# Will this change to a Trainium2 kernel pass its check?

The kernel runs 3 model parts in a row (bitnet, griffin, tinyllama) on the 8 cores of one Trainium2 chip. It is written with Tile and Bass and kept as a source tree under src/, which a build step joins into one file. The check builds it, runs it in the instruction-level simulator with the race detector on, and compares the outputs with a reference. The source before the change passes.

## The change

~~~diff
--- a/src/bitnet/down.py
+++ b/src/bitnet/down.py
@@ -1,29 +1,34 @@
-from src.bitnet.blocks import halves, hid_landing, mine, parts, size, tail_landing
+from src.bitnet.blocks import hid_landing, mine, parts, size, tail_landing
 from src.bitnet.config import FF_BLOCKS, TOKENS
 from src.common.dims import ALU, CORES, P
 from src.common.matmul import Turns, accumulate
-def group(k, g, ready=lambda: None):
+def pieces(k, g, ready=lambda: None):
     nc, ar, n = k.nc, k.ar, size(g)
     x2, y = parts(ar.sb("b_x2"), g), parts(ar.sb("b_y"), g)
     hid, tail = hid_landing(k, g), tail_landing(k, g)
-    h, ht = ar.sb("b_hidh")[:, :, :, halves(g)], ar.sb("b_hidth")[:, :, halves(g)]
     inner = [slice(i * n, (i + 1) * n) for i in range(FF_BLOCKS)]
-    for i, at in enumerate(inner):
-        nc.vector.tensor_copy(h[:, i], hid[:, :, at][:, :, mine(k, n)])
-    nc.vector.tensor_copy(ht, tail[:, :, mine(k, n)])
-    for j in range(3):
-        if j == 2:
-            pairs = [(ar.sb("b_wdx")[:, r, i, :], h[:, i, r, :]) for i in range(FF_BLOCKS) for r in range(CORES)]
-            pairs += [(ar.sb("b_wdtx")[:, r, :], ht[:, r, :]) for r in range(CORES)]
-        else:
-            cols = slice(j * P, j * P + P)
-            pairs = [(ar.sb("b_wd")[:, r, i, cols], hid[:, r, at]) for i, at in enumerate(inner) for r in range(CORES)]
-            pairs += [(ar.sb("b_wdt")[:, r, cols], tail[:, r, :]) for r in range(CORES)]
+    def halved():
+        h, ht = ar.sb(f"b_hidh{g}"), ar.sb(f"b_hidth{g}")
+        for i, at in enumerate(inner):
+            nc.vector.tensor_copy(h[:, i], hid[:, :, at][:, :, mine(k, n)])
+        nc.vector.tensor_copy(ht[:], tail[:, :, mine(k, n)])
+        out = [(ar.sb("b_wdx")[:, r, i, :], h[:, i, r, :]) for i in range(FF_BLOCKS) for r in range(CORES)]
+        return out + [(ar.sb("b_wdtx")[:, r, :], ht[:, r, :]) for r in range(CORES)]
+    def full(j):
+        cols = slice(j * P, j * P + P)
+        out = [(ar.sb("b_wd")[:, r, i, cols], hid[:, r, at]) for i, at in enumerate(inner) for r in range(CORES)]
+        return out + [(ar.sb("b_wdt")[:, r, cols], tail[:, r, :]) for r in range(CORES)]
+    def block(j):
+        pairs = halved() if j == 2 else full(j)
         ps = ar.bank("b_down", j, (P, n if j < 2 else n // 2), k.f32)
         accumulate(nc, ps[:], pairs)
         nc.vector.tensor_tensor(y[j], ps[:], x2[j], ALU.add)
         if j == 1:
             ready()
+    return [lambda j=j: block(j) for j in range(3)]
+def group(k, g, ready=lambda: None):
+    for piece in pieces(k, g, ready):
+        piece()
 def rows(k):
     ar = k.ar
     turns = Turns(k.nc, ar, "b_rows")
--- a/src/bitnet/plan.py
+++ b/src/bitnet/plan.py
@@ -1,7 +1,7 @@
 from src.bitnet.config import CHUNKS, D, FF_BLOCKS, FF_OWN, FF_TAIL, HALF_T, KV_OWN, OWN, PIECES, RUN, T, TOKENS
 from src.common.arena import Item
 from src.common.dims import BF, CORES, F32, P
-from src.common.stages import B_ATTN, B_DOWN, B_IN, B_KV, B_OUT, B_Q, B_UP, G_OUT, LOAD, T_OUT
+from src.common.stages import B_ATTN, B_DOWN, B_IN, B_KV, B_OUT, B_Q, B_UP, G_GATE, G_OUT, LOAD, T_OUT
 ITEMS = [
     *(Item(f"b_x{b}_{i}", (m, s.stop - s.start), BF, LOAD, B_IN) for b, (_, m) in enumerate(TOKENS) for i, s in enumerate(PIECES)),
     Item("b_junk", (P, 3, D), BF, B_IN, B_IN),
@@ -26,14 +26,14 @@
     Item("b_wqx", (P, CHUNKS, P), BF, LOAD, B_ATTN),
     Item("b_wo", (P, CHUNKS, 256), BF, LOAD, B_OUT),
     Item("b_wox", (P, CHUNKS, P), BF, LOAD, B_OUT),
-    Item("b_wgu0", (P, 8, 2 * FF_OWN), BF, LOAD, B_UP),
-    Item("b_wgu1", (P, 8, 2 * FF_OWN), BF, LOAD, B_UP),
-    Item("b_wgu2", (P, 4, 2 * FF_OWN), BF, LOAD, B_UP),
-    Item("b_wgut", (P, CHUNKS, P), BF, B_ATTN, B_UP),
-    Item("b_wd", (P, CORES, FF_BLOCKS, 256), BF, B_Q, B_DOWN),
-    Item("b_wdx", (P, CORES, FF_BLOCKS, P), BF, B_OUT, B_DOWN),
-    Item("b_wdt", (FF_TAIL, CORES, 256), BF, B_Q, B_DOWN),
-    Item("b_wdtx", (FF_TAIL, CORES, P), BF, B_OUT, B_DOWN),
+    Item("b_wgu0", (P, 8, 2 * FF_OWN), BF, LOAD, G_GATE),
+    Item("b_wgu1", (P, 8, 2 * FF_OWN), BF, LOAD, G_GATE),
+    Item("b_wgu2", (P, 4, 2 * FF_OWN), BF, LOAD, G_GATE),
+    Item("b_wgut", (P, CHUNKS, P), BF, B_ATTN, G_GATE),
+    Item("b_wd", (P, CORES, FF_BLOCKS, 256), BF, B_Q, G_OUT),
+    Item("b_wdx", (P, CORES, FF_BLOCKS, P), BF, B_OUT, G_OUT),
+    Item("b_wdt", (FF_TAIL, CORES, 256), BF, B_Q, G_OUT),
+    Item("b_wdtx", (FF_TAIL, CORES, P), BF, B_OUT, G_OUT),
     Item("b_krot", (P, 3, 2, P), BF, B_Q, B_Q),
     Item("b_ktmp", (P, 3, 4, 2, 64), BF, B_Q, B_Q),
     Item("b_kT", (P, 2, T), BF, B_Q, B_ATTN),
@@ -46,16 +46,16 @@
     Item("b_soft", (P, 4), F32, B_ATTN, B_ATTN, 6),
     Item("b_mix", (P, OWN), BF, B_ATTN, B_OUT),
     Item("b_mixh", (P, CHUNKS, HALF_T), BF, B_OUT, B_OUT),
-    Item("b_hidh", (P, FF_BLOCKS, CORES, HALF_T), BF, B_UP, B_DOWN),
-    Item("b_hidth", (FF_TAIL, CORES, HALF_T), BF, B_UP, B_DOWN),
-    Item("b_x2", (P, OWN), F32, B_OUT, B_DOWN),
+    *(Item(f"b_hidh{g}", (P, FF_BLOCKS, CORES, n // 2), BF, B_DOWN, G_OUT if g == 2 else B_DOWN) for g, (_, n) in enumerate(TOKENS)),
+    *(Item(f"b_hidth{g}", (FF_TAIL, CORES, n // 2), BF, B_DOWN, G_OUT if g == 2 else B_DOWN) for g, (_, n) in enumerate(TOKENS)),
+    Item("b_x2", (P, OWN), F32, B_OUT, G_OUT),
     Item("b_x2g", (P, OWN), BF, B_OUT, B_UP),
     Item("b_sq", (P, OWN), BF, B_OUT, B_UP),
     Item("b_part", (1, T), F32, B_OUT, B_UP),
-    *(Item(f"b_rstd2_{g}", (P, n), F32, B_UP, B_UP) for g, (_, n) in enumerate(TOKENS)),
-    Item("b_act", (P, 3, P), F32, B_UP, B_UP, 3),
-    *(Item(f"b_hid{g}", (P, FF_BLOCKS * n), BF, B_UP, B_DOWN) for g, (_, n) in enumerate(TOKENS)),
-    *(Item(f"b_hidt{g}", (FF_TAIL, n), BF, B_UP, B_DOWN) for g, (_, n) in enumerate(TOKENS)),
+    *(Item(f"b_rstd2_{g}", (P, n), F32, B_UP, G_GATE if g == 2 else B_UP) for g, (_, n) in enumerate(TOKENS)),
+    Item("b_act", (P, 3, P), F32, B_UP, G_GATE, 3),
+    *(Item(f"b_hid{g}", (P, FF_BLOCKS * n), BF, B_UP, G_OUT if g == 2 else B_DOWN) for g, (_, n) in enumerate(TOKENS)),
+    *(Item(f"b_hidt{g}", (FF_TAIL, n), BF, B_UP, G_OUT if g == 2 else B_DOWN) for g, (_, n) in enumerate(TOKENS)),
     Item("b_y", (P, OWN), BF, B_UP, G_OUT),
     Item("b_yrow", (P, 3, 256), BF, B_DOWN, T_OUT),
     Item("b_yrowx", (64, 3, P), BF, B_DOWN, T_OUT),
--- a/src/bitnet/up.py
+++ b/src/bitnet/up.py
@@ -20,28 +20,33 @@
     for i in range(2):
         src = k.ar.sb(f"b_wgu{part}")[:, :, i * FF_OWN + FF_BLOCKS * P : (i + 1) * FF_OWN]
         k.nc.vector.tensor_copy(k.ar.sb("b_wgut")[:, chunks, 64 * i : 64 * i + FF_TAIL], src)
-def group(k, g, between=lambda: None):
-    nc, ar, n, held = k.nc, k.ar, size(g), None
+def pieces(k, g, between=lambda: None):
+    nc, ar, n, held = k.nc, k.ar, size(g), {}
     acts = moving(x2_landing(k, g), g)
-    for j in range(FF_BLOCKS):
-        ps = [ar.bank("b_up", 2 * (FF_BLOCKS * g + j) + i, (P, n), k.f32) for i in range(2)]
+    def block(j):
+        ps = held[j] = [ar.bank("b_up", 2 * (FF_BLOCKS * g + j) + i, (P, n), k.f32) for i in range(2)]
         for i in range(2):
             accumulate(nc, ps[i][:], [(weight(k, c, i * FF_OWN + j * P), a) for c, a in acts])
             if (j, i) == (0, 0):
                 between()
         if j == 0:
             rstd_sum(k, g)
-            held = ps
-            continue
+            return
         if j == 1:
             rstd_spread(k, g)
-            leave(k, g, 0, held)
+            leave(k, g, 0, held[0])
         leave(k, g, j, ps)
-    k.marks[f"hid_{g}"] = k.ex.gather(hid_landing(k, g), ar.sb(f"b_hid{g}")[:])
-    ps, tail = ar.bank("b_tail", 0, (P, n), k.f32), ar.sb(f"b_hidt{g}")
-    accumulate(nc, ps[:], [(ar.sb("b_wgut")[:, c, :], a) for c, a in acts])
-    square_relu(k, g, tail, tail[:], ps, ps, FF_TAIL, 64)
-    k.ex.gather(tail_landing(k, g), tail[:])
+        if j == FF_BLOCKS - 1:
+            k.marks[f"hid_{g}"] = k.ex.gather(hid_landing(k, g), ar.sb(f"b_hid{g}")[:])
+    def tail():
+        ps, out = ar.bank("b_tail", 0, (P, n), k.f32), ar.sb(f"b_hidt{g}")
+        accumulate(nc, ps[:], [(ar.sb("b_wgut")[:, c, :], a) for c, a in acts])
+        square_relu(k, g, out, out[:], ps, ps, FF_TAIL, 64)
+        k.ex.gather(tail_landing(k, g), out[:])
+    return [lambda j=j: block(j) for j in range(FF_BLOCKS)] + [tail]
+def group(k, g, between=lambda: None):
+    for piece in pieces(k, g, between):
+        piece()
 def leave(k, g, j, ps):
     hid = k.ar.sb(f"b_hid{g}")
     square_relu(k, g, hid, hid[:, j * size(g) : (j + 1) * size(g)], ps[0], ps[1], P)
--- a/src/griffin/down.py
+++ b/src/griffin/down.py
@@ -3,7 +3,7 @@
 from src.griffin.config import FF_BLOCKS, OWN_H, T, TH, slot, tokens
 from src.griffin.up import hidden
 def landing(k, h):
-    return k.ex.view("ex_a", OWN_H, 4096 + h * CORES * OWN_H)
+    return k.ex.view("ex_a", OWN_H, h * CORES * OWN_H)
 def project(k, h):
     nc, ar = k.nc, k.ar
     hid, mine = ar.sb(f"g_hid{h}"), ar.sb(f"g_part{h}")
--- a/src/griffin/gates.py
+++ b/src/griffin/gates.py
@@ -1,6 +1,8 @@
-from src.common.dims import ACT, ALU
-from src.griffin.config import OWN, TH, slot, tokens
-from src.griffin.proj import landed, sums
+from src.common.dims import ACT, ALU, CORES
+from src.griffin.config import OWN_H, TH, slot, tokens
+from src.griffin.proj import landed, sums, u_landing
+def landing(k, h):
+    return k.ex.view("ex_a", OWN_H, h * CORES * OWN_H)
 def run(k, h):
     ar, got = k.ar, {}
     tiles = [ar.next("g_gate") for _ in range(2)]
@@ -9,7 +11,7 @@
         if i % 2:
             gates(k, h, i // 2, tiles[i // 2], got[i - 1], ps)
     blocks = [(ar.sb(w), j) for j in range(2) for w in ("g_wr", "g_wi")]
-    sums(k, f"g_gates{h}", blocks, landed(k.ex.view("ex_b", OWN, 4096), h), leave)
+    sums(k, f"g_gates{h}", blocks, landed(u_landing(k, h)), leave)
     for j in range(2):
         k.nc.scalar.activation(tiles[j][:, 3, :], tiles[j][:, 3, :], ACT.Sqrt, bias=1.0)
         scan(k, h, j, tiles[j])
@@ -34,5 +36,5 @@
     mine = ar.sb("g_mix")[:, slot(h)]
     nc.vector.tensor_tensor(mine[:, j * TH : (j + 1) * TH], trail[:, tokens(h)], ar.sb("g_side")[:, j, tokens(h)], ALU.mult)
     if j == 1:
-        k.marks[f"g_{h}"] = k.ex.gather(k.ex.view("ex_a", OWN)[:, :, slot(h)], mine)
+        k.marks[f"g_{h}"] = k.ex.gather(landing(k, h), mine)
 
--- a/src/griffin/out.py
+++ b/src/griffin/out.py
@@ -1,7 +1,8 @@
 from src.bitnet.blocks import parts
 from src.common import norms
 from src.common.dims import ACT, ALU
-from src.griffin.config import D, EPS, OWN, TH, slot, tokens
+from src.griffin import enter, gates
+from src.griffin.config import D, EPS, TH, slot, tokens
 from src.griffin.proj import landed, sums
 def run(k, h):
     nc, ar = k.nc, k.ar
@@ -13,10 +14,10 @@
         nc.vector.scalar_tensor_tensor(x2, ps[:], k.cols.col("g_b_o", j), y[j], ALU.add, ALU.add)
         nc.vector.tensor_scalar(mine[:, at], x2, k.cols.col("g_g_m", j), None, ALU.mult)
         if j == 1:
-            k.marks[f"x2b_{h}"] = k.ex.gather(k.ex.view("ex_b", OWN)[:, :, slot(h)], mine)
+            k.marks[f"x2b_{h}"] = k.ex.gather(enter.landing(k, h), mine)
         nc.scalar.activation(sq[j], x2, ACT.Square)
     blocks = [(ar.sb("g_wo"), j) for j in range(2)]
-    sums(k, f"g_out{h}", blocks, landed(k.ex.view("ex_a", OWN), h), leave)
+    sums(k, f"g_out{h}", blocks, landed(gates.landing(k, h)), leave)
     part = ar.sb("g_part")[:, tokens(h)]
     norms.partial_sums(nc, ar, part, sq, "g_stat")
     k.ex.stack(ar.sb("ex_p0")[:, tokens(h)], part)
--- a/src/griffin/plan.py
+++ b/src/griffin/plan.py
@@ -8,22 +8,22 @@
     Item("g_wr", (P, CHUNKS, 256), BF, B_UP, G_GATE),
     Item("g_wi", (P, CHUNKS, 256), BF, B_UP, G_GATE),
     Item("g_wo", (P, CHUNKS, 256), BF, B_UP, G_OUT),
-    Item("g_wg", (P, CHUNKS, FF_OWN), BF, B_DOWN, G_UP),
+    Item("g_wg", (P, CHUNKS, FF_OWN), BF, G_OUT, G_UP),
     Item("g_wm", (P, CHUNKS, FF_OWN), BF, B_DOWN, G_UP),
-    Item("g_wd", (P, FF_BLOCKS, D), BF, B_DOWN, G_DOWN),
+    Item("g_wd", (P, FF_BLOCKS, D), BF, G_OUT, G_DOWN),
     Item("g_col", (P, 32), F32, B_UP, G_DOWN),
     Item("g_xg", (P, OWN), BF, B_UP, G_PROJ),
     Item("g_sq", (P, OWN), BF, B_UP, G_OUT),
     Item("g_part", (1, 2 * T), F32, B_UP, G_UP),
-    Item("g_rstd", (P, T), F32, B_DOWN, G_PROJ),
+    Item("g_rstd", (P, T), F32, G_PROJ, G_PROJ),
     Item("g_rstd0", (P, TH), F32, G_UP, G_UP),
     Item("g_rstd1", (P, TH), F32, G_UP, G_UP),
     Item("g_diag", (P, TAPS, 2, P), BF, B_UP, G_PROJ),
     Item("g_pad", (P, 2, T + TAPS - 1), BF, B_UP, G_PROJ),
-    Item("g_tmp", (P, TH), F32, B_DOWN, G_UP, 8),
-    Item("g_side", (P, 2, T), F32, B_DOWN, G_GATE),
-    Item("g_u", (P, 2, T), F32, B_DOWN, G_GATE),
-    Item("g_ub", (P, OWN), BF, B_DOWN, G_GATE),
+    Item("g_tmp", (P, TH), F32, G_PROJ, G_UP, 8),
+    Item("g_side", (P, 2, T), F32, G_PROJ, G_GATE),
+    Item("g_u", (P, 2, T), F32, G_PROJ, G_GATE),
+    Item("g_ub", (P, OWN), BF, G_PROJ, G_GATE),
     Item("g_gate", (P, 6, TH), F32, G_GATE, G_GATE, 4),
     Item("g_trail", (P, 2, T), F32, G_GATE, G_GATE),
     Item("g_mix", (P, OWN), BF, G_GATE, G_OUT),
--- a/src/griffin/proj.py
+++ b/src/griffin/proj.py
@@ -1,9 +1,11 @@
-from src.common.dims import ACT, ALU, P
+from src.common.dims import ACT, ALU, CORES, P
 from src.common.matmul import Sum
-from src.griffin.config import CHUNKS, OWN, TAPS, TH, slot, tokens
+from src.griffin.config import CHUNKS, OWN_H, TAPS, TH, slot, tokens
 from src.griffin.enter import landing, rstd_spread, rstd_sum
-def landed(every, h):
-    return [every[:, c // 2, slot(h)][:, (c % 2) * TH : (c % 2 + 1) * TH] for c in range(CHUNKS)]
+def landed(every):
+    return [every[:, c // 2, (c % 2) * TH : (c % 2 + 1) * TH] for c in range(CHUNKS)]
+def u_landing(k, h):
+    return k.ex.view("ex_b", OWN_H, (2 + h) * CORES * OWN_H)
 def block(w, j, acts):
     return [(w[:, c, j * P : j * P + P], a) for c, a in enumerate(acts)]
 def sums(k, banks, blocks, acts, leave, first=0):
@@ -12,10 +14,9 @@
         Sum(k.nc, ps[:], len(acts)).add(block(w, j, acts))
         leave(i, ps)
 def run(k, h):
-    ar, every, ps = k.ar, landing(k, h), []
-    acts = [every[:, c // 2, (c % 2) * TH : (c % 2 + 1) * TH] for c in range(CHUNKS)]
+    ar, ps = k.ar, []
     steps = [lambda: None, lambda: rstd_sum(k, h), lambda: rstd_spread(k, h), lambda: None]
-    sums(k, f"g_proj{h}", [(ar.sb(w), j) for w in ("g_wu", "g_wy") for j in range(2)], acts, lambda i, p: (ps.append(p), steps[i]()))
+    sums(k, f"g_proj{h}", [(ar.sb(w), j) for w in ("g_wu", "g_wy") for j in range(2)], landed(landing(k, h)), lambda i, p: (ps.append(p), steps[i]()))
     for j in range(2):
         u(k, h, j, ps[j])
     for j in range(2):
@@ -42,7 +43,7 @@
         pad = ar.sb("g_pad")[:, j, :]
         Sum(nc, ps[:, j, :], TAPS).add([(ar.sb("g_diag")[:, i, j, :], pad[:, h * TH + i : h * TH + i + TH]) for i in range(TAPS)])
     nc.scalar.copy(mine, ps[:].rearrange("p j t -> p (j t)"))
-    k.marks[f"u_{h}"] = k.ex.gather(k.ex.view("ex_b", OWN, 4096)[:, :, slot(h)], mine)
+    k.marks[f"u_{h}"] = k.ex.gather(u_landing(k, h), mine)
     nc.vector.tensor_copy(ar.sb("g_u")[:, :, at], ps[:])
 def zero_pad(k):
     k.nc.gpsimd.memset(k.ar.sb("g_pad")[:, :, : TAPS - 1], 0.0)
--- a/src/griffin/up.py
+++ b/src/griffin/up.py
@@ -1,12 +1,13 @@
 from src.common.dims import ACT, ALU
-from src.griffin.config import FF_BLOCKS, OWN, TH
+from src.griffin import enter
+from src.griffin.config import FF_BLOCKS, TH
 from src.griffin.out import rstd_spread, rstd_sum
 from src.griffin.proj import landed, sums
 def hidden(j):
     return slice(j * TH, (j + 1) * TH)
 def run(k, h):
     ar, held = k.ar, []
-    acts = landed(k.ex.view("ex_b", OWN), h)
+    acts = landed(enter.landing(k, h))
     for j in range(FF_BLOCKS):
         sums(k, f"g_up{h}", [(ar.sb(w), j) for w in ("g_wg", "g_wm")], acts, lambda i, ps: held.append(ps), 2 * j)
         if j == 0:
--- a/src/schedule.py
+++ b/src/schedule.py
@@ -1,6 +1,7 @@
 from src.bitnet import attend, down, load, norm_in, out, qkv, up
 from src.common import consts
 from src.common.dims import ACT
+from src.common.weave import Weave
 from src.griffin import down as g_down
 from src.griffin import enter, gates, proj, rates
 from src.griffin import load as g_load
@@ -76,22 +77,28 @@
     tables_of_all(k)
     k.stream.run("g_wu", "g_wy", "g_wr", "g_wi", "g_wo")
     up.group(k, 1)
-    up.group(k, 2)
-    k.stream.run("g_wm", "g_wg")
+    weave = Weave()
+    weave.add(up.pieces(k, 2))
+    k.stream.run("g_wm")
     for h in range(2):
         down.group(k, h, lambda: enter.ready(k, h))
         enter.squares(k, h)
+        weave.fill(h == 0)
     k.nc.scalar.preload_act_table(ACT.Gelu_apprx_tanh)
-def griffin(k):
+    return weave
+def griffin(k, weave):
     proj.run(k, 0)
-    down.group(k, 2)
+    weave.fill(2)
     proj.run(k, 1)
     k.nc.scalar.preload_act_table(ACT.Exp)
-    for h in range(2):
-        gates.run(k, h)
-    k.stream.run("g_wd", after="g_1")
+    gates.run(k, 0)
+    weave.fill(1)
+    gates.run(k, 1)
+    k.stream.run("g_wg", "g_wd", after="g_1")
+    weave.add(down.pieces(k, 2))
     for h in range(2):
         g_out.run(k, h)
+        weave.fill(2)
     k.stream.run("t_k", "t_wk1", "t_wv", "t_wq", "t_v", after="x2b_1")
     down.rows(k)
     for h in range(2):
@@ -120,7 +127,6 @@
     t_out.finish(k)
 def run(k):
     with k.tc.manual_schedule():
-        bitnet(k)
-        griffin(k)
+        griffin(k, bitnet(k))
         tinyllama(k)
 
~~~

## Review

The change imports src/common/weave.py. How does Weave order the added pieces, and what do add and fill do with their arguments?

~~~text
$ cat -n src/common/weave.py | sed -n '1,16p'
1	class Weave:
2	    def __init__(self):
3	        self.todo = []
4	    def add(self, pieces):
5	        self.todo += pieces
6	    def fill(self, n=1):
7	        for piece in self.todo[:n]:
8	            piece()
9	        self.todo = self.todo[n:]
10	    def rest(self):
11	        self.fill(len(self.todo))
12	def in_steps(steps, n):
13	    for t in range(n + len(steps) - 1):
14	        for s, step in enumerate(steps):
15	            if 0 <= t - s < n:
16	                step(t - s)
~~~

weave.fill calls pieces in order and skips silently when none remain. At which offsets of the exchange buffers do hid_landing, tail_landing and x2_landing in src/bitnet/blocks.py lie for each group?

~~~text
$ cat -n src/bitnet/blocks.py | sed -n '1,45p'
1	from concourse import bass
2	from src.bitnet.config import FF_BLOCKS, FF_TAIL, KV_OWN, TOKENS
3	from src.common.dims import CORES
4	def size(g):
5	    return TOKENS[g][1]
6	def span(g):
7	    a, n = TOKENS[g]
8	    return slice(a, a + n)
9	def halves(g):
10	    a, n = TOKENS[g]
11	    return slice(a // 2, (a + n) // 2)
12	def part(g):
13	    a, n = TOKENS[g]
14	    return slice(5 * a // 2, 5 * (a + n) // 2)
15	def inner(n):
16	    return slice(0, n), slice(n, 2 * n), slice(2 * n, 5 * n // 2)
17	def whole(k, name, g):
18	    return k.ar.sb(name)[:, part(g)]
19	def parts(own, g):
20	    return [own[:, part(g)][:, s] for s in inner(size(g))]
21	def kv_landing(k, g):
22	    name, at = (("ex_a", 7680), ("ex_b", 6400), ("ex_b", 7680))[g]
23	    return k.ex.view(name, 2 * KV_OWN, at, rows=size(g))
24	def mix_landing(k, g):
25	    return k.ex.view("ex_a", 5 * size(g) // 2, 3 * CORES * TOKENS[g][0])
26	def x2_landing(k, g):
27	    return k.ex.view("ex_b", 5 * size(g) // 2, CORES * part(g).start) if g < 2 else k.ex.view("ex_a", 5 * size(g) // 2, 7680)
28	def hid_landing(k, g):
29	    return k.ex.view("ex_a", FF_BLOCKS * size(g), FF_BLOCKS * CORES * TOKENS[g][0])
30	def tail_landing(k, g):
31	    return k.ex.view("ex_t", size(g), CORES * TOKENS[g][0], rows=FF_TAIL)
32	def moving(every, g):
33	    s = inner(size(g))
34	    full = [(2 * r + j, every[:, r, s[j]]) for j in range(2) for r in range(CORES)]
35	    return full + [(16 + q, every[:, q::4, s[2]]) for q in range(4)]
36	def mine(k, n, engine=None):
37	    return bass.ds(k.core(engine or k.nc.vector).half * (n // 2), n // 2)
38	def half_moving(k, every, g, t):
39	    n, copy = size(g), k.nc.vector.tensor_copy
40	    s = inner(n)
41	    for j in range(2):
42	        copy(t[:, j:16:2, :], every[:, :, s[j]][:, :, mine(k, n)])
43	    extra = every.rearrange("p (h q) f -> p h q f", h=2)[:, bass.ds(k.core(k.nc.vector).half, 1), :, s[2]]
44	    copy(t[:, 16:, :], extra.squeeze(1))
45	    return [(c, t[:, c, :]) for cs in (range(0, 16, 2), range(1, 16, 2), range(16, 20)) for c in cs]
~~~

ex_a is taken by mix_landing, hid_landing and x2_landing of group 2; the g_mix gather and the griffin down landing lie there too, before the change as after it. What are the sizes in src/griffin/config.py that fix these offsets?

~~~text
$ grep -rnE '^[A-Z_0-9, ]+ = |^def |^    return' src/griffin/config.py
1:T, D = 256, 2048
2:HALVES, TH = 2, 128
3:CHUNKS = D // 128
4:OWN = 2 * T
5:OWN_H = 2 * TH
6:EPS = 1e-6
7:TAPS = 4
8:RATE = 8.0
9:FF_OWN = 512
10:FF_BLOCKS = FF_OWN // 128
11:def tokens(h):
12:    return slice(h * TH, (h + 1) * TH)
13:def slot(h):
14:    return slice(h * OWN_H, (h + 1) * OWN_H)
~~~

On the bitnet side, which token groups, block counts and tail sizes does src/bitnet/config.py set for the hidden landings?

~~~text
$ grep -rnE . src/bitnet/config.py
1:T, D = 320, 2560
2:CHUNKS = D // 128
3:RUN = 4
4:PIECES = (slice(0, 1024), slice(1024, D))
5:HEAD = 128
6:TOKENS = ((0, 128), (128, 128), (256, 64))
7:HALF_T = T // 2
8:SCALE = 0.088388348
9:EPS = 1e-6
10:OWN = 2 * T + HALF_T
11:KV_OWN = 80
12:FF = 3456
13:FF_OWN = FF // 8
14:FF_BLOCKS = FF_OWN // 128
15:FF_TAIL = FF_OWN - 128 * FF_BLOCKS
16:NEXT_T, NEXT_D = 256, 2048
~~~

The config lines give hid_landing 2 as ex_a 3*8*256=6144 to 7680 and put griffin u_0 at ex_b 4096. Hazards: PSUM banks held from up block 0 over proj.run, and landings. Where is the bank plan?

~~~text
$ grep -rnE '"(b_up|b_tail|b_down|b_stat|g_stat|b_s|warm7|g_proj0|g_gates0|g_out0|g_up0|b_rows|g_conv|b_out)"|BANKS|"g_[a-z]+[01]?": ' src
src/main.py:3:from src.bitnet.plan import BANKS as b_banks
src/main.py:6:from src.common.consts import BANKS as WARM
src/main.py:12:from src.griffin.plan import BANKS as g_banks
src/main.py:16:from src.tinyllama.plan import BANKS as t_banks
src/griffin/proj.py:39:    ps = ar.bank("g_conv", h, (P, 2, TH), k.f32)
src/griffin/plan.py:39:BANKS = {
src/griffin/plan.py:40:    "g_stat": (5,), "g_conv": (5, 1), "g_proj0": (0, 1, 2, 3), "g_proj1": (4, 6, 7, 0),
src/griffin/plan.py:41:    "g_gates0": (0, 1, 6, 7), "g_gates1": (2, 3, 4, 0), "g_out0": (1, 6), "g_out1": (2, 3),
src/griffin/plan.py:42:    "g_up0": (0, 1, 2, 3), "g_up1": (4, 6, 7, 0), "g_down0": (1, 2), "g_down1": (3, 5), "g_sum": (0, 4, 6, 7), "g_rows": (4,),
src/griffin/enter.py:17:    norms.partial_sums(k.nc, ar, part, [sq[:, :TH], sq[:, TH:]], "g_stat")
src/griffin/enter.py:21:    norms.rstd_sum(k.nc, k.ar, [k.ar.sb("ex_p1")[:, tokens(h)]], k.ar.sb("g_col")[:, at : at + 1], TH, D, EPS, "g_stat")
src/griffin/enter.py:24:    norms.rstd_spread(k.nc, k.ar, k.ar.sb("g_rstd")[:, tokens(h)], k.ar.sb("g_col")[:, at : at + 1], TH, "g_stat")
src/griffin/out.py:21:    norms.partial_sums(nc, ar, part, sq, "g_stat")
src/griffin/out.py:25:    norms.rstd_sum(k.nc, k.ar, [k.ar.sb("ex_p0")[:, tokens(h)]], k.ar.sb("g_col")[:, at : at + 1], TH, D, EPS, "g_stat")
src/griffin/out.py:28:    norms.rstd_spread(k.nc, k.ar, k.ar.sb(f"g_rstd{h}"), k.ar.sb("g_col")[:, at : at + 1], TH, "g_stat")
src/schedule.py:24:    consts.warm(nc, k.ar, "warm7", 9)
src/schedule.py:26:    consts.warm(nc, k.ar, "warm7", 5)
src/schedule.py:68:    k.cols.turn("rows1", "b_s")
src/schedule.py:75:    k.cols.turn("rows", "b_s")
src/common/arena.py:5:BANKS = 8
src/common/arena.py:56:        assert k * BANK_BYTES + row_bytes(shape, dtype) <= BANKS * BANK_BYTES, shape
src/common/consts.py:5:BANKS = {"warm0": (0,), "warm4": (4,), "warm7": (7,)}
src/tinyllama/plan.py:41:BANKS = {
src/bitnet/down.py:22:        ps = ar.bank("b_down", j, (P, n if j < 2 else n // 2), k.f32)
src/bitnet/down.py:29:    turns = Turns(k.nc, ar, "b_rows")
src/bitnet/norm_in.py:10:    ps = ar.bank("b_stat", 0, (P, RUN, 8), BF)
src/bitnet/norm_in.py:39:    st, junk = k.ar.sb("b_stat"), k.ar.sb("b_junk")
src/bitnet/norm_in.py:45:    st = k.ar.sb("b_stat")
src/bitnet/norm_in.py:51:    rows = ar.bank("b_stat", 0, (P, T), k.f32)
src/bitnet/norm_in.py:52:    columns_to_rows(nc, ar, rows, ar.sb("b_stat")[:, 3:6], T)
src/bitnet/norm_in.py:60:    turns = Turns(k.nc, ar, "b_s")
src/bitnet/plan.py:19:    Item("b_stat", (P, 16), F32, LOAD, B_DOWN),
src/bitnet/plan.py:63:BANKS = {
src/bitnet/plan.py:64:    "b_x": (0, 1, 2, 3), "b_stat": (4,), "b_tables": (5, 6), "b_kv": (7, 0, 1), "b_q": (2, 3, 7),
src/bitnet/plan.py:65:    "b_s": (0, 1), "b_turn": (2, 3), "b_mix": (4,),
src/bitnet/plan.py:66:    "b_out": (6, 7, 5), "b_up": (0, 1, 2, 3, 6, 7), "b_tail": (5,), "b_down": (6, 7, 4), "b_rows": (4, 5),
src/bitnet/up.py:27:        ps = [ar.bank("b_up", 2 * (FF_BLOCKS * g + j) + i, (P, n), k.f32) for i in range(2)]
src/bitnet/up.py:41:    ps, tail = ar.bank("b_tail", 0, (P, n), k.f32), ar.sb(f"b_hidt{g}")
src/bitnet/attend.py:26:        self.s = ar.bank("b_s", self.n, (P, T), k.f32)
src/bitnet/qkv.py:10:    nc.vector.tensor_scalar(own, ps[:n], ar.sb("b_stat")[:n, 3 + g : 4 + g], None, ALU.mult)
(44 lines in all)
~~~

The plan lines are shown: b_up indices 12 and 13 over six banks give banks 0 and 1 for block 0 of group 2, and g_proj0 takes 0, 1, 2, 3. Who reads the held sums, and in which block, in src/bitnet/up.py?

~~~text
$ cat -n src/bitnet/up.py | sed -n '1,47p'
1	from src.bitnet.blocks import hid_landing, moving, size, tail_landing, x2_landing
2	from src.bitnet.out import rstd_spread, rstd_sum
3	from src.bitnet.config import CHUNKS, FF_BLOCKS, FF_OWN, FF_TAIL
4	from src.common.dims import ACT, ALU, P
5	from src.common.matmul import accumulate
6	def square_relu(k, g, tile, out, gate, up, rows, at=0):
7	    t, rstd = k.ar.next("b_act"), k.ar.sb(f"b_rstd2_{g}")
8	    a, b, c = (t[:rows, i, : size(g)] for i in range(3))
9	    def body(op):
10	        first = op("dve", lambda e: e.scalar_tensor_tensor(a, gate[:rows], 0.0, rstd[:rows], ALU.max, ALU.mult))
11	        other = op("dve", lambda e: e.tensor_tensor(b, up[at : at + rows], rstd[at : at + rows], ALU.mult))
12	        squared = op("act", lambda e: e.activation(c, a, ACT.Square), first)
13	        op("pool", lambda e: e.tensor_tensor(out, c, b, ALU.mult), other, squared)
14	    k.chain.run([t, rstd, tile, gate] + [up] * (up is not gate), body)
15	def weight(k, c, at):
16	    t = k.ar.sb(f"b_wgu{c % 2}")[:, c // 2] if c < 16 else k.ar.sb("b_wgu2")[:, c - 16]
17	    return t[:, at : at + P]
18	def pack_tails(k, part):
19	    chunks = (slice(0, 16, 2), slice(1, 16, 2), slice(16, 20))[part]
20	    for i in range(2):
21	        src = k.ar.sb(f"b_wgu{part}")[:, :, i * FF_OWN + FF_BLOCKS * P : (i + 1) * FF_OWN]
22	        k.nc.vector.tensor_copy(k.ar.sb("b_wgut")[:, chunks, 64 * i : 64 * i + FF_TAIL], src)
23	def group(k, g, between=lambda: None):
24	    nc, ar, n, held = k.nc, k.ar, size(g), None
25	    acts = moving(x2_landing(k, g), g)
26	    for j in range(FF_BLOCKS):
27	        ps = [ar.bank("b_up", 2 * (FF_BLOCKS * g + j) + i, (P, n), k.f32) for i in range(2)]
28	        for i in range(2):
29	            accumulate(nc, ps[i][:], [(weight(k, c, i * FF_OWN + j * P), a) for c, a in acts])
30	            if (j, i) == (0, 0):
31	                between()
32	        if j == 0:
33	            rstd_sum(k, g)
34	            held = ps
35	            continue
36	        if j == 1:
37	            rstd_spread(k, g)
38	            leave(k, g, 0, held)
39	        leave(k, g, j, ps)
40	    k.marks[f"hid_{g}"] = k.ex.gather(hid_landing(k, g), ar.sb(f"b_hid{g}")[:])
41	    ps, tail = ar.bank("b_tail", 0, (P, n), k.f32), ar.sb(f"b_hidt{g}")
42	    accumulate(nc, ps[:], [(ar.sb("b_wgut")[:, c, :], a) for c, a in acts])
43	    square_relu(k, g, tail, tail[:], ps, ps, FF_TAIL, 64)
44	    k.ex.gather(tail_landing(k, g), tail[:])
45	def leave(k, g, j, ps):
46	    hid = k.ar.sb(f"b_hid{g}")
47	    square_relu(k, g, hid, hid[:, j * size(g) : (j + 1) * size(g)], ps[0], ps[1], P)
~~~

In which order does src/griffin/proj.py allocate its four sums, and which engines read them before the later pieces of bitnet group 2?

~~~text
$ cat -n src/griffin/proj.py | sed -n '1,52p'
1	from src.common.dims import ACT, ALU, P
2	from src.common.matmul import Sum
3	from src.griffin.config import CHUNKS, OWN, TAPS, TH, slot, tokens
4	from src.griffin.enter import landing, rstd_spread, rstd_sum
5	def landed(every, h):
6	    return [every[:, c // 2, slot(h)][:, (c % 2) * TH : (c % 2 + 1) * TH] for c in range(CHUNKS)]
7	def block(w, j, acts):
8	    return [(w[:, c, j * P : j * P + P], a) for c, a in enumerate(acts)]
9	def sums(k, banks, blocks, acts, leave, first=0):
10	    for i, (w, j) in enumerate(blocks):
11	        ps = k.ar.bank(banks, first + i, (P, TH), k.f32)
12	        Sum(k.nc, ps[:], len(acts)).add(block(w, j, acts))
13	        leave(i, ps)
14	def run(k, h):
15	    ar, every, ps = k.ar, landing(k, h), []
16	    acts = [every[:, c // 2, (c % 2) * TH : (c % 2 + 1) * TH] for c in range(CHUNKS)]
17	    steps = [lambda: None, lambda: rstd_sum(k, h), lambda: rstd_spread(k, h), lambda: None]
18	    sums(k, f"g_proj{h}", [(ar.sb(w), j) for w in ("g_wu", "g_wy") for j in range(2)], acts, lambda i, p: (ps.append(p), steps[i]()))
19	    for j in range(2):
20	        u(k, h, j, ps[j])
21	    for j in range(2):
22	        side(k, h, j, ps[2 + j])
23	    convolve(k, h)
24	def scaled(k, h, ps):
25	    t = k.ar.next("g_tmp")
26	    k.nc.vector.tensor_tensor(t[:], ps[:], k.ar.sb("g_rstd")[:, tokens(h)], ALU.mult)
27	    return t
28	def u(k, h, j, ps):
29	    t = scaled(k, h, ps)
30	    pad = k.ar.sb("g_pad")[:, j, TAPS - 1 :]
31	    k.nc.scalar.activation(pad[:, tokens(h)], t[:], ACT.Identity, bias=k.cols.col("g_b_u", j))
32	def tap_matrices(k):
33	    for i in range(TAPS):
34	        for j in range(2):
35	            tap = k.cols.col("g_taps", 2 * i + j)
36	            k.nc.vector.tensor_scalar(k.ar.sb("g_diag")[:, i, j, :], k.ar.sb("ident")[:], tap, None, ALU.mult)
37	def convolve(k, h):
38	    nc, ar, at = k.nc, k.ar, tokens(h)
39	    ps = ar.bank("g_conv", h, (P, 2, TH), k.f32)
40	    mine = ar.sb("g_ub")[:, slot(h)]
41	    for j in range(2):
42	        pad = ar.sb("g_pad")[:, j, :]
43	        Sum(nc, ps[:, j, :], TAPS).add([(ar.sb("g_diag")[:, i, j, :], pad[:, h * TH + i : h * TH + i + TH]) for i in range(TAPS)])
44	    nc.scalar.copy(mine, ps[:].rearrange("p j t -> p (j t)"))
45	    k.marks[f"u_{h}"] = k.ex.gather(k.ex.view("ex_b", OWN, 4096)[:, :, slot(h)], mine)
46	    nc.vector.tensor_copy(ar.sb("g_u")[:, :, at], ps[:])
47	def zero_pad(k):
48	    k.nc.gpsimd.memset(k.ar.sb("g_pad")[:, :, : TAPS - 1], 0.0)
49	def side(k, h, j, ps):
50	    t = scaled(k, h, ps)
51	    out = k.ar.sb("g_side")[:, j, tokens(h)]
52	    k.nc.scalar.activation(out, t[:], ACT.Gelu_apprx_tanh, bias=k.cols.col("g_b_y", j))
~~~

up.py lines 34 and 38 hold block 0's sums until block 1; proj.py line 18 fills banks 0 to 3 first. What do the pages in docs/ say on the release of a tile, on a pool slot taken again at a fixed offset, and on deadlock?

~~~text
$ grep -rnE '[Dd]eadlock|[Rr]elease|offset=' docs
(library or docs, not printed)
~~~

The docs grep pointed to 02-tile.md line 48 (first write waits) and line 206 (deadlock). What exactly do lines 46 to 64 say?

~~~text
$ cat -n docs/trainium-docs/programming-models/02-tile.md | sed -n '44,64p'
(library or docs, not printed)
~~~

The pages say a tile's first write waits for the last use of earlier tiles on its bytes. The docs grep also pointed to 02-tile.md line 206 on slots that a later instruction of the same engine frees. What do lines 196 to 212 say of the written order under manual_schedule?

~~~text
$ cat -n docs/trainium-docs/programming-models/02-tile.md | sed -n '196,212p'
(library or docs, not printed)
~~~

The up.py lines send the readers of the held sums through k.chain.run. Can src/common/pipeline.py move those readers ahead of later written work, or does it keep the written order of each engine?

~~~text
$ cat -n src/common/pipeline.py | sed -n '1,43p'
1	from src.common.dims import ALU
2	class Pipeline:
3	    def __init__(self, k, name):
4	        self.k = k
5	        self.sems = {e: k.tc.alloc_semaphore(f"{name}_{e}", fresh=True) for e in ("pe", "dve", "act")}
6	    def run(self, steps, ps, work, leave, by_act, tiles):
7	        nc, sems = self.k.nc, self.sems
8	        done = {"dve": 0, "act": 0}
9	        left = []
10	        counts = {"pe": steps, "act": sum(map(by_act, range(steps)))}
11	        counts["dve"] = steps - counts["act"]
12	        whole = [t[:] for t in (*ps, *tiles)]
13	        with self.k.tc.tile_critical(done={(sems[e], n): whole for e, n in counts.items() if n}):
14	            for i in range(steps):
15	                if i >= len(ps):
16	                    engine, count = left[i - len(ps)]
17	                    nc.tensor.wait_ge(sems[engine], count)
18	                work(i, ps[i % len(ps)]).then_inc(sems["pe"], 1)
19	                engine = "act" if by_act(i) else "dve"
20	                done[engine] += 1
21	                left.append((engine, done[engine]))
22	                (nc.scalar if by_act(i) else nc.vector).wait_ge(sems["pe"], i + 1)
23	                leave(engine, i, ps[i % len(ps)]).then_inc(sems[engine], 1)
24	def scale_rows(nc, engine, out, ps, column, copy):
25	    if engine == "act":
26	        return nc.scalar.activation(out, ps, copy, scale=column)
27	    return nc.vector.tensor_scalar(out, ps, column, None, ALU.mult)
28	class Chain:
29	    def __init__(self, k, name):
30	        self.k = k
31	        self.sems = {e: k.tc.alloc_semaphore(f"{name}_{e}", fresh=True) for e in ("dve", "act", "pool")}
32	    def run(self, tiles, body):
33	        nc, done = self.k.nc, {}
34	        engines, counts = {"dve": nc.vector, "act": nc.scalar, "pool": nc.gpsimd}, dict.fromkeys(self.sems, 0)
35	        def op(e, emit, *after):
36	            for other, n in after:
37	                engines[e].wait_ge(self.sems[other], n)
38	            emit(engines[e]).then_inc(self.sems[e], 1)
39	            counts[e] += 1
40	            return e, counts[e]
41	        with self.k.tc.tile_critical(done=done):
42	            body(op)
43	            done.update({(self.sems[e], n): [t[:] for t in tiles] for e, n in counts.items() if n})
~~~

The accumulation helpers are the PE side of the bank conflict. On which engine do accumulate and Sum in src/common/matmul.py write the bank tiles, and do they wait for anything themselves?

~~~text
$ cat -n src/common/matmul.py | sed -n '1,26p'
1	from src.common.dims import BF
2	class Sum:
3	    def __init__(self, nc, out, n):
4	        self.nc, self.out, self.n, self.done = nc, out, n, 0
5	    def add(self, pairs):
6	        for lhsT, rhs in pairs:
7	            self.nc.tensor.matmul(self.out, lhsT, rhs, start=self.done == 0, stop=self.done == self.n - 1)
8	            self.done += 1
9	        assert self.done <= self.n
10	        return self
11	def accumulate(nc, out, pairs):
12	    Sum(nc, out, len(pairs)).add(pairs)
13	class Turns:
14	    def __init__(self, nc, ar, banks, first=0):
15	        self.nc, self.ar, self.banks, self.n = nc, ar, banks, first - 1
16	    def bank(self, shape):
17	        self.n += 1
18	        return self.ar.bank(self.banks, self.n, shape, BF)
19	    def turn(self, out, block):
20	        m = block.shape[0]
21	        self.nc.tensor.transpose(out, block, self.ar.sb("ident")[:m, :m])
22	    def leave(self, out, ps):
23	        if self.n % 2:
24	            self.nc.scalar.copy(out, ps)
25	        else:
26	            self.nc.vector.tensor_copy(out, ps)
~~~

The lines of matmul.py show the sums are written on PE, and up.py shows the held ones are read on DVE through the chain, which does not reorder. Does the check end in a cycle of waits?

## Verdict

1. The change splits bitnet up group 2: block 0 runs after down.group 0, blocks 1 and 2 after proj.run(0), the tail after gates.run 0.
2. Block 0 takes b_up indices 12 and 13 of six banks: banks 0 and 1 (up.py 27, bitnet/plan.py 66). Its two sums are held until leave in block 1 (up.py 34, 38). Before, block 1 followed at once.
3. Now proj.run(0) lies between, and g_proj0 takes banks 0, 1, 2, 3 (griffin/plan.py 40), which the change leaves alone.
4. Tile makes a first write wait for the last use of older tiles on those bytes. PE's first matmul of proj.run(0) therefore waits for the DVE reads of the held sums (up.py 10, 11). These are written after the DVE reads of the proj sums (proj.py 26). The written order is fixed, so this is a cycle, found by the build.
5. Landings: hid 2 is ex_a 6144 to 7680 and x2 2 is 7680 to 8960; the new gates and down landings end at 4096. u lands in ex_b 4096 to 8192. The new ones do not overlap the hid and x2 landings of group 2.

Forecast: deadlock.

## The check

~~~text
tile_stack_bitnet_griffin_tinyllama.py: 45 modules, 1719 lines
E   concourse.bass_interp.DeadlockException: Deadlock detected!
E   Tile bank0_238_2102 (needed by I-2103, InstMatmult from src/common/matmul.py:7) is waiting for a slot of tag 'bank0_238' (without tag= or offset=, a tile's tag is its name) of pool 'banks' (bufs=1); live tiles on the bytes of that tag's free slots: bank0_229_1936.
E   If tiles on the same bytes must be live at the same time, give one of them other bytes, for example with offset= or a larger ring window.
Core 0 deadlocked waiting for tile slot bank0_238_2102 (space=PSUM, bytes=262144, tag=Some("bank0_238_banks_98")) in I-2103
(cores stuck: [0]; every core's waits and its program are in check.log)
1 failed
~~~

## Finding the cause

The check ended at the build: I-2103 needs bank0_238 while bank0_229 is live. Block 0's held sums stay on banks 0 and 1. Does moving g_proj0 off these banks let the order run?

The message says that a matmul of src/common/matmul.py line 7 needs bank0_238 while bank0_229 is live on those bytes. The later tile is likely the first sum of proj.run(0), g_proj0 index 0, and the earlier one the first held sum of up block 0 of group 2: b_up indices 12 and 13 give banks 0 and 1. The new weave.fill(h == 0) in src/schedule.py runs block 0 after down.group 0, and weave.fill(2) runs block 1, which reads the held sums, after proj.run(0). PE waits for DVE reads that stand behind DVE's reads of the proj sums, so neither can go on. Banks 6 and 7 are last taken before proj.run(0) by down.group 1, which does not hold them.

~~~diff
--- a/src/griffin/plan.py
+++ b/src/griffin/plan.py
@@ -37,7 +37,7 @@
     Item("g_yrow", (P, 2, 256), BF, G_DOWN, T_OUT),
 ]
 BANKS = {
-    "g_stat": (5,), "g_conv": (5, 1), "g_proj0": (0, 1, 2, 3), "g_proj1": (4, 6, 7, 0),
+    "g_stat": (5,), "g_conv": (5, 1), "g_proj0": (2, 3, 6, 7), "g_proj1": (4, 6, 7, 0),
     "g_gates0": (0, 1, 6, 7), "g_gates1": (2, 3, 4, 0), "g_out0": (1, 6), "g_out1": (2, 3),
     "g_up0": (0, 1, 2, 3), "g_up1": (4, 6, 7, 0), "g_down0": (1, 2), "g_down1": (3, 5), "g_sum": (0, 4, 6, 7), "g_rows": (4,),
 }
~~~

The build should get past the slot on bank 0, since g_proj0 uses banks 2, 3, 6 and 7, and up blocks 1 and 2 take those after the proj sums are read. The check likely passes; what remains open is b_stat, read after B_DOWN, whose bytes another tile may hold.

~~~text
tile_stack_bitnet_griffin_tinyllama.py: 45 modules, 1719 lines
Relative error of output 0 in the simulator: 5.371e-03
Relative error of output 1 in the simulator: 6.940e-03
Relative error of output 2 in the simulator: 7.062e-03
1 passed
~~~

## Why

In the changed src/schedule.py, block 0 of bitnet's up group 2 runs before proj.run(0), and block 1, where DVE reads block 0's held sums, after it. Both held sums and g_proj0's first two sums lay in PSUM banks 0 and 1. So PE's first projection matmul waited for reads written behind DVE's reads of the projection sums. The build stopped: I-2103, a matmul, needed bank0_238 while bank0_229 was live. The message does not name the owners of these tiles; setting g_proj0 to banks 2, 3, 6, 7, with nothing else altered, made the check pass, which bears the mechanism out. In these runs, held sums on banks 0 and 1 failed when proj.run(0), on those same banks, came before their readers, and held when the readers came first or proj.run(0) used other banks.

Read before the verdict: src/common/weave.py:1-16, src/bitnet/blocks.py:1-45, src/bitnet/up.py:1-47, src/griffin/proj.py:1-52, docs/trainium-docs/programming-models/02-tile.md:44-64, docs/trainium-docs/programming-models/02-tile.md:196-212, src/common/pipeline.py:1-43, src/common/matmul.py:1-26.
